# Will this change to a Trainium2 kernel pass its check?

The kernel runs 3 model parts in a row (gte, moonl, ernie) on the 8 cores of one Trainium2 chip. It is written with Tile and Bass and kept as a source tree under src/, which a build step joins into one file. The check builds it, runs it in the instruction-level simulator with the race detector on, and compares the outputs with a reference. The source before the change passes.

## The change

~~~diff
--- a/src/gte/attend.py
+++ b/src/gte/attend.py
@@ -1,4 +1,4 @@
-from concourse import mybir
+from concourse import bass, mybir
 from src.common import clock, softmax, stream
 from src.common.order import whole
 from src.gte.config import SCALE, TILE_COL, TILE_ROWS
@@ -93,7 +93,7 @@
     else:
         nc.vector.wait_ge(s.dve[3], 6)
         nc.vector.tensor_tensor(p.qz[2][0:64, :], t[0][0:64, :], t[1][0:64, :], OP.add).then_inc(s.dve[3], 1)
-def maxima(nc, c, p, a, s):
+def maxima(nc, c, p, a, s, pid):
     for n in range(10):
         if n < 9:
             rows = TILE_ROWS[n % 3]
@@ -110,6 +110,7 @@
             scaled(nc, p, a, s, 0)
     for k in range(1, 4):
         scaled(nc, p, a, s, k)
+    nc.vector.tensor_copy(p.xown[:], p.xt[:, :, bass.ds(80 * pid, 80)]).then_inc(s.dve[3], 1)
 def weights(nc, p, a, s):
     values(nc, p, a, s, 0)
     for n in range(9):
@@ -134,13 +135,13 @@
     nc.vector.wait_ge(s.act[1], 2 * k + 2)
     out = p.mix_send[h // 2][64 * (h % 2) : 64 * (h % 2) + 64].rearrange("p s i -> p (s i)")
     nc.vector.tensor_tensor(out[:, cols], a.bank(bank)[0:64, cols], p.rec[h][:, cols], OP.mult).then_inc(s.dve[2], 1)
-def run(tc, nc, c, p, a, s, loads):
+def run(tc, nc, c, p, a, s, pid, loads):
     done = {}
     with tc.tile_critical(name="gte_attend", done=done):
         stream.issue(nc, s.load, loads)
         stream.list_done(done, s.load, loads)
         matmuls(nc, c, p, a, s)
-        maxima(nc, c, p, a, s)
+        maxima(nc, c, p, a, s, pid)
         weights(nc, p, a, s)
         done[(s.pe[0], 9)] = whole(*p.qz, *p.kt, *a.pair[0:2])
         done[(s.pe[1], 9)] = whole(*p.qz, *p.kt, c.ones, *p.diag, *a.pair[0:3])
@@ -151,6 +152,7 @@
         done[(s.dve[2], 2)] = whole(p.mix_send[0])
         done[(s.dve[2], 4)] = whole(p.mix_send[1], *p.rec, a.pair[3])
         done[(s.dve[3], 7)] = whole(p.bcol, p.cst, p.csq, *p.t, p.qz[2], a.pair[3])
+        done[(s.dve[3], 8)] = whole(p.xown)
         done[(s.pool[0], 2)] = whole(p.kt[1], *p.t)
         done[(s.act[0], 9)] = whole(*p.pt, *a.pair[0:3])
         done[(s.act[1], 8)] = whole(*p.rec, a.pair[3])
--- a/src/gte/mix.py
+++ b/src/gte/mix.py
@@ -1,5 +1,5 @@
 from types import SimpleNamespace
-from concourse import bass, mybir
+from concourse import mybir
 from src.common import clock, consts, norm, stream
 from src.common.order import whole
 ACT = mybir.ActivationFunctionType
@@ -19,9 +19,6 @@
                 if mix is p.mix[1] and m == g == 0:
                     last.then_inc(s.pe[1], 1)
     return last
-def own_block(nc, p, s, pid):
-    nc.vector.tensor_copy(p.xown[:], p.xt[:, :, bass.ds(80 * pid, 80)]).then_inc(s.dve[1], 1)
-    nc.tensor.wait_ge(s.dve[1], 1)
 def piece(nc, p, s, q):
     out = p.x1_send[q][:].rearrange("p (g h) (k i) -> p h g k i", h=2, k=3)
     src = [p.x1[:, 3 * q : 3 * q + 3, 40 * h : 40 * h + 40].unsqueeze(1).broadcast_to([128, 4, 3, 40]) for h in range(2)]
@@ -29,7 +26,7 @@
     nc.scalar.copy(out[:, 1], src[1]).then_inc(s.act[1], 1)
     nc.vector.wait_ge(s.dve[0], 4 + 2 * q)
     nc.vector.tensor_copy(out[:, 0], src[0]).then_inc(s.dve[2], 1)
-def run(tc, nc, c, p, a, s, pid, loads):
+def run(tc, nc, c, p, a, s, loads):
     z = a.bank(0)[:, 0:480].rearrange("p (m r) -> p m r", m=6)
     stat = [a.bank(2)[:, 0:80], a.bank(3)[:, 0:80]]
     done = {}
@@ -37,7 +34,6 @@
         nc.sync.wait_ge(s.pe[1], 1)
         stream.issue(nc, s.load, loads)
         stream.list_done(done, s.load, loads)
-        own_block(nc, p, s, pid)
         projection(nc, c, p, a, s, z).then_inc(s.pe[0], 1)
         norm.layer_norm(nc, s, c, z, scratch(p), consts.columns(c, "gte_g_a"), consts.columns(c, "gte_b_a"), c.eps_gte[:], stat, (a.bank(1), 3, 12), p.x1, 1, 0, 0,
                         then=lambda q: piece(nc, p, s, q))
@@ -45,7 +41,6 @@
         done[(s.pe[1], 1)] = whole(p.mix[1])
         done[(s.pe[0], 3)] = whole(c.ident, c.ones, p.xown, p.wo_a, p.wo_b, *p.mix, p.zb, p.sq, *a.pair[0:2])
         done[(s.act[0], 4)] = whole(p.zb, p.c, p.sq, p.r, c.eps_gte, *a.pair[0:2])
-        done[(s.dve[1], 1)] = whole(p.xown, p.xt)
         done[(s.act[1], 1)] = whole(p.x1_send[0])
         done[(s.act[1], 2)] = whole(p.x1_send[1], p.x1)
         done[(s.dve[2], 1)] = whole(p.x1_send[0])
--- a/src/schedule.py
+++ b/src/schedule.py
@@ -37,12 +37,12 @@
     wide, keys, values = moonl_load.ffn_loads(m, ins), ernie_load.key_loads(e, ins), ernie_load.value_loads(e, ins)
     of_ernie = lambda *names: ernie_load.weight_loads(e, ins, names)
     gte_project.run(tc, nc, c, g, a, s, pid, gte_mix.loads(g, ins) + moonl_load.loads(m, ins) + gte_ffn.loads(g, ins))
-    gte_attend.run(tc, nc, c, g, a, s, wide[0:1] + moonl_load.angle_loads(m, ins))
+    gte_attend.run(tc, nc, c, g, a, s, pid, wide[0:1] + moonl_load.angle_loads(m, ins))
     for i in range(2):
         exchange.scatter(cc, i, g.mix[i][:], g.mix_send[i][:])
     moonl_load.spread_angles(tc, nc, m, s)
     consts.vector_columns(tc, nc, c, a, s)
-    gte_mix.run(tc, nc, c, g, a, s, pid, keys[0:2])
+    gte_mix.run(tc, nc, c, g, a, s, keys[0:2])
     for q in range(2):
         exchange.scatter(cc, 2 + q, g.x1_all[q][:], g.x1_send[q][:])
     moonl_load.turn_angles(tc, nc, c, m, a, s)
~~~

## Review

The change moves the copy into p.xown from src/gte/mix.py to the end of maxima in src/gte/attend.py, and swaps its increment from s.dve[1] to s.dve[3]. This read of src/gte/attend.py asks which waits on s.dve[3] stand in lines 1 to 80.

~~~text
$ cat -n src/gte/attend.py | sed -n '1,80p'
1	from concourse import mybir
2	from src.common import clock, softmax, stream
3	from src.common.order import whole
4	from src.gte.config import SCALE, TILE_COL, TILE_ROWS
5	from src.gte.project import GROUPS, angles, chunk
6	OP, ACT = mybir.AluOpType, mybir.ActivationFunctionType
7	LATE_BANK = (6, 7, 6, 4, 7, 6)
8	LATE_COUNT = (1, 2, 4, 3, 5, 6)
9	ORDER = (
10	    ("L", 0), ("L", 1), ("L", 3), ("S", 0), ("S", 1), ("S", 2), ("T", 0), ("S", 3), ("L", 2),
11	    ("T", 1), ("S", 4), ("L", 4), ("T", 2), ("S", 5), ("L", 5), ("T", 3), ("S", 6), ("M", 0),
12	    ("M", 1), ("M", 2), ("T", 4), ("S", 7), ("M", 3), ("T", 5), ("S", 8), ("M", 4), ("T", 6),
13	    ("M", 5), ("T", 7), ("M", 6), ("T", 8), ("M", 7), ("M", 8),
14	)
15	PARTS = ((0, 3, 6, slice(0, 320)), (1, 6, 7, slice(0, 320)), (2, 8, 6, slice(0, 256)), (2, 9, 7, slice(256, 320)))
16	def tile_scores(nc, p, a, s, n):
17	    h, i = n // 3, n % 3
18	    rows, col, out = TILE_ROWS[i], TILE_COL[i], a.pair[n % 2]
19	    if n >= 2:
20	        nc.tensor.wait_ge(s.dve[0], n - 1)
21	    if n == 6:
22	        nc.tensor.wait_ge(s.dve[3], 7)
23	        nc.tensor.wait_ge(s.pool[0], 2)
24	    for lo, hi in ((0, 512), (512, 640)):
25	        last = nc.tensor.matmul(out[0:rows, lo:hi], p.qz[h][:, col : col + rows], p.kt[h // 2][:, lo:hi], start=True, stop=True)
26	    last.then_inc(s.pe[0], 1)
27	def late_projection(nc, c, p, a, s, n):
28	    bank = a.bank(LATE_BANK[n])
29	    if n in (2, 4, 5):
30	        nc.tensor.wait_ge(s.dve[3], {2: 2, 4: 4, 5: 6}[n])
31	    if n < 3:
32	        chunk(nc, p, bank[:, 0:320], *GROUPS[n], 1).then_inc(s.pe[3], 1)
33	        return
34	    for j in range(2 * (n - 3), min(5, 2 * (n - 3) + 2)):
35	        out = bank[:, 256 * (j % 2) : 256 * (j % 2) + 192]
36	        for k in range(6):
37	            nc.tensor.matmul(out, p.xt[:, k, 128 * j : 128 * j + 128], p.wv[:, k, :], start=k == j % 2 == 0, stop=False, skip_group_check=True)
38	        last = nc.tensor.matmul(out, c.ones[0:1, :], p.bv[:], start=False, stop=True, skip_group_check=True)
39	    last.then_inc(s.pe[3], 1)
40	def turned_tile(a, n):
41	    rows = TILE_ROWS[n % 3]
42	    return a.pair[(2, 1, 0)[max(0, n - 6)]][:, 0 : 5 * rows].rearrange("p (j q) -> p j q", j=5)
43	def turned_scores(nc, c, p, a, s, n):
44	    h, i = n // 3, n % 3
45	    rows, out, one = TILE_ROWS[i], turned_tile(a, n), dict(stop=True, skip_group_check=True)
46	    q = slice(TILE_COL[i], TILE_COL[i] + rows)
47	    nc.tensor.wait_ge(s.dve[1], n + 1)
48	    if n == 0:
49	        nc.tensor.wait_ge(s.act[2], 1)
50	    if n < 7:
51	        nc.tensor.wait_ge(s.act[0], n)
52	    for j in range(5):
53	        nc.tensor.matmul(out[:, j], p.kt[h // 2][:, 128 * j : 128 * j + 128], p.qz[h][:, q], start=j * rows in (0, 512), **one)
54	    for blocks in ((slice(0, 4), slice(4, 5)) if rows == 128 else (slice(0, 5),)):
55	        shift = p.diag[h][:, q].unsqueeze(1).broadcast_to([128, blocks.stop - blocks.start, rows])
56	        last = nc.tensor.matmul(out[:, blocks], c.ones[:], shift, start=False, **one)
57	    last.then_inc(s.pe[1], 1)
58	def mix(nc, p, a, s, n):
59	    h, i = n // 3, n % 3
60	    q = slice(TILE_COL[i], TILE_COL[i] + TILE_ROWS[i])
61	    if n == 0:
62	        nc.tensor.wait_ge(s.act[2], 3)
63	    if n in (6, 8):
64	        nc.tensor.wait_ge(s.dve[2], n // 2 - 2)
65	    nc.tensor.wait_ge(s.act[0], n + 1)
66	    for j in range(5):
67	        last = nc.tensor.matmul(a.bank(7 if n == 8 else 6 + h % 2)[:, q], p.va[:, j, h, :], p.pt[h][:, j, q], start=j == 0, stop=True, skip_group_check=True)
68	    last.then_inc(s.pe[2], 1)
69	def matmuls(nc, c, p, a, s):
70	    for what, n in ORDER:
71	        if what == "S":
72	            tile_scores(nc, p, a, s, n)
73	        elif what == "L":
74	            late_projection(nc, c, p, a, s, n)
75	        elif what == "T":
76	            turned_scores(nc, c, p, a, s, n)
77	        else:
78	            mix(nc, p, a, s, n)
79	    clock.keep(nc, c, a.bank(5), 13)
80	def late_turn(nc, p, a, s, g):
~~~

Lines 21 to 30 show tensor waits on s.dve[3] up to 7; lines 1 to 80 did not show the increments or what follows on the vector engine. This read of the rest asks for those, and what the ends of the block promise for s.dve[3].

~~~text
$ cat -n src/gte/attend.py | sed -n '80,159p'
80	def late_turn(nc, p, a, s, g):
81	    stt = nc.vector.scalar_tensor_tensor
82	    what, cols = GROUPS[g]
83	    (b, cs), third = angles(p, what), a.bank(LATE_BANK[g])[:, 0:320]
84	    t = p.t[2 * (g % 2) : 2 * (g % 2) + 2]
85	    nc.vector.wait_ge(s.pe[3], LATE_COUNT[g])
86	    if g == 2:
87	        nc.vector.wait_ge(s.pool[0], 1)
88	    stt(t[0][0:64, :], third[0:64], b[0:64, 1:2], cs[0:64, 0, cols], OP.add, OP.mult).then_inc(s.dve[3], 1)
89	    stt(t[1][0:64, :], third[64:128], b[64:128, 1:2], cs[64:128, 1, cols], OP.add, OP.mult).then_inc(s.dve[3], 1)
90	    if what == "k":
91	        nc.gpsimd.wait_ge(s.dve[3], 2 * g + 2)
92	        nc.gpsimd.tensor_tensor(p.kt[1][0:64, cols], t[0][0:64, :], t[1][0:64, :], OP.add).then_inc(s.pool[0], 1)
93	    else:
94	        nc.vector.wait_ge(s.dve[3], 6)
95	        nc.vector.tensor_tensor(p.qz[2][0:64, :], t[0][0:64, :], t[1][0:64, :], OP.add).then_inc(s.dve[3], 1)
96	def maxima(nc, c, p, a, s):
97	    for n in range(10):
98	        if n < 9:
99	            rows = TILE_ROWS[n % 3]
100	            nc.vector.wait_ge(s.pe[0], n + 1)
101	            softmax.minus_max(nc, p.negm[0:rows, n : n + 1], a.pair[n % 2][0:rows, 0:640]).then_inc(s.dve[0], 1)
102	        if n >= 1:
103	            h, i = (n - 1) // 3, (n - 1) % 3
104	            nc.vector.wait_ge(s.dve[0], n)
105	            out = p.diag[h][:, TILE_COL[i] : TILE_COL[i] + TILE_ROWS[i]]
106	            softmax.on_diagonal(nc, out, c.ident[:, 0 : TILE_ROWS[i]], p.negm[:, n - 1 : n]).then_inc(s.dve[1], 1)
107	        if 1 <= n <= 3:
108	            late_turn(nc, p, a, s, n - 1)
109	        if n == 8:
110	            scaled(nc, p, a, s, 0)
111	    for k in range(1, 4):
112	        scaled(nc, p, a, s, k)
113	def weights(nc, p, a, s):
114	    values(nc, p, a, s, 0)
115	    for n in range(9):
116	        h, i = n // 3, n % 3
117	        nc.scalar.wait_ge(s.pe[1], n + 1)
118	        out = p.pt[h][:, :, TILE_COL[i] : TILE_COL[i] + TILE_ROWS[i]]
119	        nc.scalar.activation(out, turned_tile(a, n), ACT.Exp, scale=SCALE).then_inc(s.act[0], 1)
120	        if n in (1, 2):
121	            values(nc, p, a, s, n)
122	        for k in ((0,) if n == 4 else (1,) if n == 6 else (2, 3) if n == 8 else ()):
123	            h, tiles, bank, cols = PARTS[k]
124	            nc.scalar.wait_ge(s.pe[2], tiles)
125	            softmax.inverse(nc, s.act[1], p.rec[h][:, cols], a.bank(bank)[64:128, cols], 2 * k + 1)
126	def values(nc, p, a, s, n):
127	    j = 2 * n
128	    tiles = min(2, 5 - j)
129	    nc.scalar.wait_ge(s.pe[3], LATE_COUNT[n + 3])
130	    src = a.bank(LATE_BANK[n + 3])[:, 0 : 256 * tiles].rearrange("p (j n) -> p j n", j=tiles)[:, :, 0:192].rearrange("p j (h e) -> p j h e", h=3)
131	    nc.scalar.copy(p.va[:, j : j + tiles, :, 0:64], src).then_inc(s.act[2], 1)
132	def scaled(nc, p, a, s, k):
133	    h, _, bank, cols = PARTS[k]
134	    nc.vector.wait_ge(s.act[1], 2 * k + 2)
135	    out = p.mix_send[h // 2][64 * (h % 2) : 64 * (h % 2) + 64].rearrange("p s i -> p (s i)")
136	    nc.vector.tensor_tensor(out[:, cols], a.bank(bank)[0:64, cols], p.rec[h][:, cols], OP.mult).then_inc(s.dve[2], 1)
137	def run(tc, nc, c, p, a, s, loads):
138	    done = {}
139	    with tc.tile_critical(name="gte_attend", done=done):
140	        stream.issue(nc, s.load, loads)
141	        stream.list_done(done, s.load, loads)
142	        matmuls(nc, c, p, a, s)
143	        maxima(nc, c, p, a, s)
144	        weights(nc, p, a, s)
145	        done[(s.pe[0], 9)] = whole(*p.qz, *p.kt, *a.pair[0:2])
146	        done[(s.pe[1], 9)] = whole(*p.qz, *p.kt, c.ones, *p.diag, *a.pair[0:3])
147	        done[(s.pe[2], 9)] = whole(p.va, *p.pt, a.pair[3])
148	        done[(s.pe[3], 6)] = whole(p.wk, p.wq, p.wv, p.xt, p.xq, p.bv, *a.pair[2:4])
149	        done[(s.dve[0], 9)] = whole(p.negm, *a.pair[0:2])
150	        done[(s.dve[1], 9)] = whole(c.ident, p.negm, *p.diag)
151	        done[(s.dve[2], 2)] = whole(p.mix_send[0])
152	        done[(s.dve[2], 4)] = whole(p.mix_send[1], *p.rec, a.pair[3])
153	        done[(s.dve[3], 7)] = whole(p.bcol, p.cst, p.csq, *p.t, p.qz[2], a.pair[3])
154	        done[(s.pool[0], 2)] = whole(p.kt[1], *p.t)
155	        done[(s.act[0], 9)] = whole(*p.pt, *a.pair[0:3])
156	        done[(s.act[1], 8)] = whole(*p.rec, a.pair[3])
157	        done[(s.act[2], 3)] = whole(p.va, *a.pair[2:4])
~~~

Line 153 releases s.dve[3] at 7 for other tiles, and the new line releases 8 for p.xown only, while p.xt stands at line 148 under s.pe[3] at 6, a tensor count. This read of src/gte/mix.py asks how p.xown and p.xt were used and released after the old copy.

~~~text
$ cat -n src/gte/mix.py | sed -n '1,75p'
1	from types import SimpleNamespace
2	from concourse import bass, mybir
3	from src.common import clock, consts, norm, stream
4	from src.common.order import whole
5	ACT = mybir.ActivationFunctionType
6	def loads(p, ins):
7	    by_group = ins["gte_w_o"][:].rearrange("(g f) n -> f g n", g=4)
8	    return [(p.wo_a, p.wo_a[:], by_group[0:128]), (p.wo_b, p.wo_b[:], by_group[128:192])]
9	def scratch(p):
10	    return SimpleNamespace(zb=p.zb, c=p.c, sq=p.sq, r=p.r, n=p.n)
11	def projection(nc, c, p, a, s, z):
12	    flat = dict(stop=True, skip_group_check=True)
13	    clock.keep(nc, c, a.bank(1), 1)
14	    nc.tensor.matmul(z.rearrange("p m i -> p (m i)"), c.ident[:], p.xown[:].rearrange("p k i -> p (k i)"), start=True, **flat)
15	    for w, mix in ((p.wo_a, p.mix[0]), (p.wo_b, p.mix[1])):
16	        for m in range(6):
17	            for g in range(4):
18	                last = nc.tensor.matmul(z[:, m, :], w[:, g, 128 * m : 128 * m + 128], mix[:, 2 * g : 2 * g + 2, :], start=False, **flat)
19	                if mix is p.mix[1] and m == g == 0:
20	                    last.then_inc(s.pe[1], 1)
21	    return last
22	def own_block(nc, p, s, pid):
23	    nc.vector.tensor_copy(p.xown[:], p.xt[:, :, bass.ds(80 * pid, 80)]).then_inc(s.dve[1], 1)
24	    nc.tensor.wait_ge(s.dve[1], 1)
25	def piece(nc, p, s, q):
26	    out = p.x1_send[q][:].rearrange("p (g h) (k i) -> p h g k i", h=2, k=3)
27	    src = [p.x1[:, 3 * q : 3 * q + 3, 40 * h : 40 * h + 40].unsqueeze(1).broadcast_to([128, 4, 3, 40]) for h in range(2)]
28	    nc.scalar.wait_ge(s.dve[0], 4 + 2 * q)
29	    nc.scalar.copy(out[:, 1], src[1]).then_inc(s.act[1], 1)
30	    nc.vector.wait_ge(s.dve[0], 4 + 2 * q)
31	    nc.vector.tensor_copy(out[:, 0], src[0]).then_inc(s.dve[2], 1)
32	def run(tc, nc, c, p, a, s, pid, loads):
33	    z = a.bank(0)[:, 0:480].rearrange("p (m r) -> p m r", m=6)
34	    stat = [a.bank(2)[:, 0:80], a.bank(3)[:, 0:80]]
35	    done = {}
36	    with tc.tile_critical(name="gte_mix", done=done):
37	        nc.sync.wait_ge(s.pe[1], 1)
38	        stream.issue(nc, s.load, loads)
39	        stream.list_done(done, s.load, loads)
40	        own_block(nc, p, s, pid)
41	        projection(nc, c, p, a, s, z).then_inc(s.pe[0], 1)
42	        norm.layer_norm(nc, s, c, z, scratch(p), consts.columns(c, "gte_g_a"), consts.columns(c, "gte_b_a"), c.eps_gte[:], stat, (a.bank(1), 3, 12), p.x1, 1, 0, 0,
43	                        then=lambda q: piece(nc, p, s, q))
44	        nc.scalar.preload_act_table(ACT.Gelu_apprx_tanh)
45	        done[(s.pe[1], 1)] = whole(p.mix[1])
46	        done[(s.pe[0], 3)] = whole(c.ident, c.ones, p.xown, p.wo_a, p.wo_b, *p.mix, p.zb, p.sq, *a.pair[0:2])
47	        done[(s.act[0], 4)] = whole(p.zb, p.c, p.sq, p.r, c.eps_gte, *a.pair[0:2])
48	        done[(s.dve[1], 1)] = whole(p.xown, p.xt)
49	        done[(s.act[1], 1)] = whole(p.x1_send[0])
50	        done[(s.act[1], 2)] = whole(p.x1_send[1], p.x1)
51	        done[(s.dve[2], 1)] = whole(p.x1_send[0])
52	        done[(s.dve[2], 2)] = whole(p.x1_send[1], p.x1)
53	        done[(s.dve[0], 6)] = whole(p.zb, p.n, p.c, p.r, p.x1, c.cols, *a.pair[0:2])
~~~

The hazards open so far are four: bytes under p.xown shared with a tile live during gte_attend, bytes under p.xt reused before the copy has read them, an unordered read of p.xown by a later engine, and counts on s.dve[1] and s.dve[3]. Where does src/ name xown and xt?

~~~text
$ grep -rnE 'xown|\bxt\b' src
src/gte/mix.py:14:    nc.tensor.matmul(z.rearrange("p m i -> p (m i)"), c.ident[:], p.xown[:].rearrange("p k i -> p (k i)"), start=True, **flat)
src/gte/mix.py:23:    nc.vector.tensor_copy(p.xown[:], p.xt[:, :, bass.ds(80 * pid, 80)]).then_inc(s.dve[1], 1)
src/gte/mix.py:46:        done[(s.pe[0], 3)] = whole(c.ident, c.ones, p.xown, p.wo_a, p.wo_b, *p.mix, p.zb, p.sq, *a.pair[0:2])
src/gte/mix.py:48:        done[(s.dve[1], 1)] = whole(p.xown, p.xt)
src/gte/project.py:8:    w, x = (p.wk, p.xt) if what == "k" else (p.wq, p.xq)
src/gte/project.py:89:        done[(s.pe[0], 3)] = whole(p.wk, p.wq, p.xt, p.xq, *a.pair[0:2])
src/gte/rows.py:33:        out, src = own_order(t, p.xt[:]), split(t, bank)
src/gte/rows.py:53:    nc.vector.tensor_copy(p.xq[:].rearrange("p k (s i) -> p k s i", i=40), half(p.xt[:], pid)).then_inc(s.dve[1], 1)
src/gte/rows.py:73:        done[(s.act[0], 2)] = whole(p.xt, a.pair[1], a.pair[0])
src/gte/rows.py:74:        done[(s.dve[0], 3)] = whole(p.xt, *a.pair[0:3])
src/gte/plan.py:16:    p.xt = a.at("kv", 10880, "gte_xt", [128, 6, 640])
src/gte/plan.py:27:    p.xown = a.at("kv", 34592, "gte_xown", [128, 6, 80])
src/gte/attend.py:37:            nc.tensor.matmul(out, p.xt[:, k, 128 * j : 128 * j + 128], p.wv[:, k, :], start=k == j % 2 == 0, stop=False, skip_group_check=True)
src/gte/attend.py:148:        done[(s.pe[3], 6)] = whole(p.wk, p.wq, p.wv, p.xt, p.xq, p.bv, *a.pair[2:4])
~~~

The grep showed every xown and xt in src/, with p.xt placed in kv at 10880 and p.xown in kv at 34592 by src/gte/plan.py lines 16 and 27. Which tiles, those of other models included, does src/ place in the same region kv, and at which offsets?

~~~text
$ grep -rnE 'at\("kv"|"kv"' src
src/gte/plan.py:13:    p.rows = a.at("kv", 0, "gte_rows", [128, 5, 768])
src/gte/plan.py:14:    p.cs = a.at("kv", 7680, "gte_cs", [128, 2, 5, 32])
src/gte/plan.py:15:    p.cs4 = a.at("kv", 8320, "gte_cs4", [128, 2, 5, 128])
src/gte/plan.py:16:    p.xt = a.at("kv", 10880, "gte_xt", [128, 6, 640])
src/gte/plan.py:17:    p.xq = a.at("kv", 18560, "gte_xq", [128, 6, 320])
src/gte/plan.py:18:    p.cst = a.at("kv", 22400, "gte_cst", [128, 2, 640])
src/gte/plan.py:19:    p.csq = a.at("kv", 24960, "gte_csq", [128, 2, 320])
src/gte/plan.py:20:    p.kt = [a.at("kv", 26240 + 1280 * i, f"gte_kt{i}", [128, 640]) for i in range(2)]
src/gte/plan.py:21:    p.va = a.at("kv", 28800, "gte_va", [128, 5, 3, 128])
src/gte/plan.py:22:    p.brow = a.at("kv", 32640, "gte_brow", [1, 2, 256])
src/gte/plan.py:23:    p.bv = a.at("kv", 33664, "gte_bv", [1, 192])
src/gte/plan.py:24:    p.bcol = a.at("kv", 34048, "gte_bcol", [128, 4], F32)
src/gte/plan.py:25:    p.swap = a.at("kv", 34080, "gte_swap", [128, 128])
src/gte/plan.py:27:    p.xown = a.at("kv", 34592, "gte_xown", [128, 6, 80])
src/ernie/plan.py:12:    p.v = a.at("kv", 0, "ernie_v", [128, 6, 11, 128])
src/ernie/plan.py:13:    p.kt = a.at("kv", 16896, "ernie_kt", [128, 6, 1408])
src/ernie/plan.py:14:    p.k = [a.at("kv", 2816 * u, f"ernie_k{u}", [128, 11, 128]) for u in range(6)]
src/moonl/load.py:7:    return [stream.whole_weight(w, ins["moonl_w_" + n]) for w, n in ((p.wkv, "kv"), (p.wq, "q"), (p.lift, "lift"))]
src/common/arena.py:7:    "kv": (110848, 35584),
~~~

Lines 13 to 27 of src/gte/plan.py put p.xown at 34592, past gte_swap at 34080, and src/ernie/plan.py lines 12 to 14 put ernie tiles over p.xt. The read of src/schedule.py asks what stands between gte_attend and gte_mix and where ernie tiles are first written.

~~~text
$ cat -n src/schedule.py | sed -n '1,80p'
1	from src.common import consts, exchange, sems, turn
2	from src.common.arena import Arena
3	from src.ernie import attend as ernie_attend
4	from src.ernie import enter as ernie_enter
5	from src.ernie import ffn as ernie_ffn
6	from src.ernie import finish as ernie_finish
7	from src.ernie import load as ernie_load
8	from src.ernie import mix as ernie_mix
9	from src.ernie import plan as ernie_plan
10	from src.gte import attend as gte_attend
11	from src.gte import ffn as gte_ffn
12	from src.gte import finish as gte_finish
13	from src.gte import mix as gte_mix
14	from src.gte import plan as gte_plan
15	from src.gte import project as gte_project
16	from src.gte import rows as gte_rows
17	from src.moonl import attend as moonl_attend
18	from src.moonl import enter as moonl_enter
19	from src.moonl import ffn as moonl_ffn
20	from src.moonl import finish as moonl_finish
21	from src.moonl import load as moonl_load
22	from src.moonl import mix as moonl_mix
23	from src.moonl import plan as moonl_plan
24	from src.moonl import project as moonl_project
25	def run(tc, ins, outs):
26	    nc = tc.nc
27	    a, s = Arena(nc), sems.alloc(tc)
28	    c, g, m, e = consts.place(a), gte_plan.place(a), moonl_plan.place(a), ernie_plan.place(a)
29	    landing = [t[:] for t in (*g.mix, *g.x1_all, *g.y_all, g.y0_all, *m.h_all, m.lk_all, m.mix, *m.h2_all, *m.y_all, m.y1_all, e.x_all, e.q_all, e.mix_all, e.z, e.y_all)]
30	    with tc.manual_schedule(), exchange.opened(tc, landing, 26) as cc:
31	        program(tc, nc, ins, outs, cc, a, s, c, g, m, e)
32	def program(tc, nc, ins, outs, cc, a, s, c, g, m, e):
33	    pid, rank = nc.vector.partition_id(), nc.sync.partition_id()
34	    nc.scalar.preload_act_table_set("natural_log_exp_and_others")
35	    gte_rows.run(tc, nc, c, g, a, s, ins, pid, consts.loads(c, ins) + ernie_load.angle_loads(e, ins))
36	    consts.masks(tc, nc, c, s)
37	    wide, keys, values = moonl_load.ffn_loads(m, ins), ernie_load.key_loads(e, ins), ernie_load.value_loads(e, ins)
38	    of_ernie = lambda *names: ernie_load.weight_loads(e, ins, names)
39	    gte_project.run(tc, nc, c, g, a, s, pid, gte_mix.loads(g, ins) + moonl_load.loads(m, ins) + gte_ffn.loads(g, ins))
40	    gte_attend.run(tc, nc, c, g, a, s, wide[0:1] + moonl_load.angle_loads(m, ins))
41	    for i in range(2):
42	        exchange.scatter(cc, i, g.mix[i][:], g.mix_send[i][:])
43	    moonl_load.spread_angles(tc, nc, m, s)
44	    consts.vector_columns(tc, nc, c, a, s)
45	    gte_mix.run(tc, nc, c, g, a, s, pid, keys[0:2])
46	    for q in range(2):
47	        exchange.scatter(cc, 2 + q, g.x1_all[q][:], g.x1_send[q][:])
48	    moonl_load.turn_angles(tc, nc, c, m, a, s)
49	    moonl_load.pack(tc, nc, c, m, s)
50	    gte_ffn.run(tc, nc, c, g, a, s, moonl_load.mix_loads(m, ins) + keys[2:5])
51	    for q in range(3):
52	        exchange.scatter(cc, 4 + q, g.y_all[q][:], g.y_send[q][:])
53	    ernie_load.turn_keys(tc, nc, c, e, a, s, (0, 1))
54	    gte_finish.run(tc, nc, c, g, a, s, wide[1:2] + of_ernie("k", "v") + keys[5:6])
55	    moonl_enter.run(tc, nc, c, m, a, s, g.y0, pid)
56	    for q in range(2):
57	        exchange.gather(cc, 7 + q, m.h_all[q][:], m.h[q][:].rearrange("p k i -> p (k i)"))
58	    exchange.gather(cc, 9, m.lk_all[:], m.lk[:].rearrange("p k i -> p (k i)"))
59	    turn.rows(tc, nc, c, a, s, "gte_out_rows", g.y0, g.y0_rows)
60	    moonl_project.pads(tc, nc, m, s)
61	    moonl_project.run(tc, nc, c, m, a, s, wide[2:4] + of_ernie("q"))
62	    exchange.credit(cc, 22)
63	    exchange.to_first(tc, cc, 10, g.y0_all[:], g.y0_rows[:])
64	    moonl_attend.run(tc, nc, c, m, a, s, [])
65	    exchange.scatter(cc, 11, m.mix[:], m.mix_send[:])
66	    ernie_load.turn_keys(tc, nc, c, e, a, s, (2, 3))
67	    moonl_mix.run(tc, nc, c, m, a, s, g.y0, values[0:2] + of_ernie("o"))
68	    for q in range(2):
69	        exchange.scatter(cc, 12 + q, m.h2_all[q][:], m.h2_send[q][:])
70	    ernie_load.turn_keys(tc, nc, c, e, a, s, (4, 5))
71	    moonl_ffn.run(tc, nc, c, m, a, s, values[2:6] + of_ernie("gate", "up", "down"))
72	    for q in range(4):
73	        exchange.scatter(cc, 14 + q, m.y_all[q][:], m.y_send[q][:])
74	    ernie_load.build_turn(tc, nc, c, e, a, s)
75	    moonl_finish.run(tc, nc, c, m, a, s, e.x_send)
76	    exchange.gather(cc, 18, e.x_all[:], e.x_send[:])
77	    turn.rows(tc, nc, c, a, s, "moonl_out_rows", m.y1, m.y1_rows)
78	    ernie_enter.run(tc, nc, c, e, a, s, pid)
79	    gte_finish.store(nc, g, outs[0], rank)
80	    exchange.scatter(cc, 24, e.q_all[:], e.q_send[:])
~~~

schedule.py runs exchange.scatter, spread_angles and vector_columns between the two blocks. Both blocks hand done to tile_critical and fill in its keys at their ends, and s.dve[1] counts from 1 in gte_mix though gte_attend releases it at 9. Which page of docs/ speaks of tile_critical and done?

~~~text
$ grep -rnE 'tile_critical|done=' docs
(library or docs, not printed)
~~~

The grep pointed to docs/trainium-docs/programming-models/02-tile.md lines 118 to 160. Does that page say what happens to p.xt when a release key misses one of its readers, and how counts on shared semaphores carry over?

~~~text
$ cat -n docs/trainium-docs/programming-models/02-tile.md | sed -n '114,172p'
(library or docs, not printed)
~~~

The key of p.xt in gte_attend is s.pe[3] at 6, which does not count the new copy. Which engine issues the loads in src/common/stream.py?

~~~text
$ grep -rnE . src/common/stream.py
1:RING = 8
2:def issue(nc, ring, loads):
3:    for i, (_, dst, src) in enumerate(loads):
4:        if i >= RING:
5:            nc.sync.wait_ge(*there(ring, i - RING))
6:        nc.sync.dma_start(out=dst, in_=src).then_inc(ring[i % RING], 16)
7:def there(ring, i):
8:    return ring[i % RING], 16 * (i // RING + 1)
9:def list_done(done, ring, loads):
10:    for i, (t, _, _) in enumerate(loads):
11:        done.setdefault(there(ring, i), []).append(t[:])
12:def by_rows(w):
13:    return w.rearrange("(c p) n -> p c n", p=128)
14:def whole_weight(t, w):
15:    return t, t[:], by_rows(w[:])
16:def small(nc, sem, loads):
17:    for _, dst, src in loads:
18:        nc.scalar.dma_start(out=dst, in_=src).then_inc(sem, 16)
~~~

stream.py line 6 issues loads on nc.sync. The kv grep put ernie_k3 to k5, at 2816 times u, over p.xt. Which tiles does key_loads in src/ernie/load.py write, in which order, and do other lines there write kv bytes by another engine?

~~~text
$ cat -n src/ernie/load.py | sed -n '1,60p'
1	from concourse import mybir
2	from src.common import stream
3	from src.common.order import whole
4	OP = mybir.AluOpType
5	def angle_loads(p, ins):
6	    return [(p.cs, p.cs[i : i + 1, :], ins["ernie_" + n][:]) for i, n in enumerate(("cos", "sin"))]
7	def of_sequence(cache, u):
8	    return cache[u, 0].rearrange("(p j) e -> p j e", p=128)
9	def key_loads(p, ins):
10	    return [(p.k[u], p.k[u][:], of_sequence(ins["ernie_k_past"], u)) for u in range(6)]
11	def value_loads(p, ins):
12	    return [(p.v, p.v[:, u], of_sequence(ins["ernie_v_past"], u)) for u in range(6)]
13	def weight_loads(p, ins, names):
14	    by_name = dict(q=p.wq, k=p.wk, v=p.wv, o=p.wo, gate=p.gate, up=p.up, down=p.down)
15	    return [stream.whole_weight(by_name[n], ins["ernie_w_" + n]) for n in names]
16	def build_turn(tc, nc, c, p, a, s):
17	    bank, done = a.bank_bf(7), {}
18	    with tc.tile_critical(name="ernie_turn", done=done):
19	        pairs = p.cs2[:].rearrange("p (i two) -> p i two", two=2)
20	        for side in range(2):
21	            last = nc.vector.tensor_copy(pairs[:, :, side], p.cs[:])
22	        last.then_inc(s.dve[0], 1)
23	        nc.tensor.wait_ge(s.dve[0], 1)
24	        nc.tensor.transpose(bank[:, 0:2], p.cs2[:], c.ident[0:2, 0:2]).then_inc(s.pe[0], 1)
25	        nc.vector.wait_ge(s.pe[0], 1)
26	        nc.vector.tensor_copy(p.cols[:], bank[:, 0:2]).then_inc(s.dve[0], 1)
27	        nc.vector.wait_ge(s.dve[0], 2)
28	        nc.vector.tensor_scalar(p.turn_a[:], c.swap_signed[:], p.cols[:, 1:2], None, OP.mult).then_inc(s.dve[0], 1)
29	        nc.vector.wait_ge(s.dve[0], 3)
30	        nc.vector.scalar_tensor_tensor(c.turn[:], c.ident[:], p.cols[:, 0:1], p.turn_a[:], OP.mult, OP.add).then_inc(s.dve[0], 1)
31	        done[(s.pe[0], 1)] = whole(p.cs2, c.ident, a.pair[3])
32	        done[(s.dve[0], 4)] = whole(p.cs, p.cs2, p.cols, p.turn_a, c.swap_signed, c.ident, c.turn, a.pair[3])
33	def turn_keys(tc, nc, c, p, a, s, seqs):
34	    done, n = {}, len(seqs)
35	    with tc.tile_critical(name="ernie_keys", done=done):
36	        for i, u in enumerate(seqs):
37	            both = a.pair[2 + i % 2][:].bitcast(p.kt.dtype)
38	            if i >= 2:
39	                nc.tensor.wait_ge((s.dve[0], s.act[0])[i % 2], i // 2)
40	            for j in range(11):
41	                last = nc.tensor.transpose(both[:, 128 * j : 128 * j + 128], p.k[u][:, j, :], c.ident[:])
42	            last.then_inc(s.pe[0], 1)
43	            if i % 2:
44	                nc.scalar.wait_ge(s.pe[0], i + 1)
45	                nc.scalar.copy(p.kt[:, u, :], both[:, 0:1408]).then_inc(s.act[0], 1)
46	            else:
47	                nc.vector.wait_ge(s.pe[0], i + 1)
48	                nc.vector.tensor_copy(p.kt[:, u, :], both[:, 0:1408]).then_inc(s.dve[0], 1)
49	        done[(s.pe[0], n)] = whole(*(p.k[u] for u in seqs), c.ident, *a.pair[2 : 2 + min(2, n)])
50	        done[(s.dve[0], (n + 1) // 2)] = whole(p.kt, a.pair[2])
51	        if n > 1:
52	            done[(s.act[0], n // 2)] = whole(p.kt, a.pair[3])
~~~

Lines 88 to 95 of src/gte/attend.py add three increments to s.dve[3] for a q group and two for a k group, so the total of 7 rests on GROUPS. What is GROUPS in src/gte/project.py?

~~~text
$ cat -n src/gte/project.py | sed -n '1,60p'
1	from concourse import mybir
2	from src.common import stream
3	from src.common.order import whole
4	from src.gte.rows import half, swap_halves
5	OP, ACT = mybir.AluOpType, mybir.ActivationFunctionType
6	GROUPS = (("k", slice(0, 320)), ("k", slice(320, 640)), ("q", slice(0, 320)))
7	def chunk(nc, p, out, what, cols, m):
8	    w, x = (p.wk, p.xt) if what == "k" else (p.wq, p.xq)
9	    for k in range(6):
10	        last = nc.tensor.matmul(out, w[:, k, 128 * m : 128 * m + 128], x[:, k, cols], start=k == 0, stop=k == 5)
11	    return last
12	def angles(p, what):
13	    return (p.bcol[:, 2:4], p.cst) if what == "k" else (p.bcol[:, 0:2], p.csq)
14	def pack(nc, c, p, s):
15	    for copy in swap_halves(nc.vector, p.brow[:]) + swap_halves(nc.vector, p.wk[:]):
16	        copy.then_inc(s.dve[3], 1)
17	    view = lambda t: t[:].rearrange("p (h two e) -> p h two e", two=2, e=32)
18	    for side in range(2):
19	        nc.gpsimd.tensor_copy(view(p.swap)[:, :, side, :], view(c.ident)[:, :, 1 - side, :]).then_inc(s.pool[2], 1)
20	    for copy in swap_halves(nc.gpsimd, p.wq[:]):
21	        copy.then_inc(s.pool[2], 1)
22	def biases(nc, c, p, a, s):
23	    nc.tensor.wait_ge(s.dve[3], 2)
24	    for m in range(4):
25	        row = p.brow[:, m // 2, 128 * (m % 2) : 128 * (m % 2) + 128]
26	        last = nc.tensor.matmul(a.bank(7)[:, m : m + 1], row, c.ones[0:1, 0:1], start=m == 0, stop=True, skip_group_check=True)
27	    last.then_inc(s.pe[1], 1)
28	    nc.vector.wait_ge(s.pe[1], 1)
29	    nc.vector.tensor_copy(p.bcol[:], a.bank(7)[:, 0:4]).then_inc(s.dve[2], 1)
30	def turn_angles(nc, c, p, a, s):
31	    for i in range(2):
32	        bank = a.bank_bf(5 + i)[:, 0:640]
33	        for t in range(5):
34	            last = nc.tensor.transpose(bank[:, 128 * t : 128 * t + 128], p.cs4[:, i, t, :], c.ident[:])
35	        last.then_inc(s.pe[2], 1)
36	        out = p.cst[:, i : i + 1, :].rearrange("p o (s i) -> p o s i", i=80)
37	        nc.scalar.wait_ge(s.pe[2], 1 + i)
38	        nc.scalar.copy(out[:, 0, :, 64:80], bank[:, 0:128].rearrange("p (s i) -> p s i", i=16)).then_inc(s.act[0], 1)
39	        nc.scalar.copy(out[:, 0, :, 0:64], bank[:, 128:640].rearrange("p (s i) -> p s i", i=64)).then_inc(s.act[0], 1)
40	def rounded(nc, p, a, s, g):
41	    nc.scalar.wait_ge(s.pe[0], g + 1)
42	    if g == 0:
43	        nc.scalar.wait_ge(s.dve[2], 1)
44	    nc.scalar.activation(p.qk[g][:], a.bank(g)[:, 0:320], ACT.Identity, bias=angles(p, GROUPS[g][0])[0][:, 0:1]).then_inc(s.act[2], 1)
45	def exchanged(nc, p, a, s, g):
46	    nc.tensor.wait_ge(s.act[2], g + 1)
47	    if g == 0:
48	        nc.tensor.wait_ge(s.pool[2], 2)
49	    if g == 2:
50	        nc.tensor.wait_ge(s.act[0], 2)
51	    nc.tensor.matmul(a.bank(3 + g)[:, 0:320], p.swap[:], p.qk[g][:], start=True, stop=True).then_inc(s.pe[3], 1)
52	def turns(nc, p, a, s, pid):
53	    nc.vector.wait_ge(s.act[0], 4)
54	    for g, (what, cols) in enumerate(GROUPS):
55	        cs, t = angles(p, what)[1], p.t[2 * (g % 2) : 2 * (g % 2) + 2]
56	        if g == 2:
57	            nc.vector.tensor_copy(p.csq[:].rearrange("p k (s i) -> p k s i", i=40), half(p.cst[:], pid)).then_inc(s.dve[2], 1)
58	            nc.vector.wait_ge(s.dve[2], 2)
59	            nc.vector.wait_ge(s.pool[0], 1)
60	        nc.vector.wait_ge(s.act[2], g + 1)
~~~

GROUPS has two k groups and one q group, so s.dve[3] gets 2+2+2+1=7 before the copy and 8 with it. Loads over p.xt are on nc.sync behind line 37 of src/gte/mix.py if no other writer exists. Do the loads of src/gte/ffn.py go through stream.issue on nc.sync?

~~~text
$ cat -n src/gte/ffn.py | sed -n '1,50p'
1	from concourse import mybir
2	from src.common import clock, feed, stream
3	from src.common.order import whole
4	FEED = feed.Feed((128,) * 6, contraction=3, outputs=6, rows=320, activation=mybir.ActivationFunctionType.Gelu_apprx_tanh)
5	def loads(p, ins):
6	    return [stream.whole_weight(w, ins["gte_w_" + n]) for w, n in ((p.gate, "gate"), (p.up, "up"), (p.down, "down"))]
7	def run(tc, nc, c, p, a, s, loads):
8	    done = {}
9	    with tc.tile_critical(name="gte_ffn", done=done):
10	        clock.keep(nc, c, a.bank(4), 5)
11	        nc.sync.wait_ge(s.pe[2], 1)
12	        stream.issue(nc, s.load, loads)
13	        stream.list_done(done, s.load, loads)
14	        feed.hidden(nc, p, a, s, FEED, p.x1_all)
15	        nc.scalar.preload_act_table_set("natural_log_exp_and_others")
16	        feed.parts(nc, p, a, s, FEED)
17	        feed.list_done(done, p, a, s, FEED, p.x1_all)
18	        done[(s.pe[1], FEED.outputs)] += whole(c.ones)
~~~

What does the check say of the changed kernel, given that the p.xt release without a key for the moved copy is the risk that weighs most?

## Verdict

1. The change moves the vector copy from p.xt into p.xown to the end of maxima in gte_attend, counted on s.dve[3] instead of s.dve[1].
2. Memory: p.xown lies in kv at 34592; ernie_kt ends at 16896+6*1408*2=33792 and gte_swap at 34080+128*2=34336, so no kv tile shares its bytes.
3. Reader: own_block made tensor wait. Now done lists p.xown under s.dve[3] at 8, so Tile makes the matmul at mix.py line 14 wait for it.
4. Counts: late_turn adds 2+2+3=7, the copy the eighth, all on vector. The wait for 7 at attend.py line 22 precedes the mixes, act[1] at 8 and so the copy. Total and largest listed value are both 8. gte_mix drops its increment, wait and key of s.dve[1] together; Tile counts from each entry.
5. Heaviest risk: p.xt is listed under s.pe[3] at 6 only, which does not cover the copy. Its next writers are ernie_k3 to k5 and ernie_kt for u=0. The key loads run on nc.sync, behind mix.py line 37, whose s.pe[1] increment follows the matmul that waited for the copy. The kt write at load.py lines 47 and 48 follows tensor work on keys loaded there. The gap is ordered anyway.
6. Blocking: the copy ends vector's list after scaled; nothing ahead waits for it. Residual: scatter's internals were not read. Likely passes.

Forecast: passes.

## The check

~~~text
tile_stack_gte_moonl_ernie.py: 38 modules, 1696 lines
Relative error of output 0 in the simulator: 4.545e-03
Relative error of output 1 in the simulator: 7.542e-03
Relative error of output 2 in the simulator: 9.207e-03
1 passed
~~~

## What the pass rests on

The check passed with relative errors up to 9.207e-03. The choice that weighs most is the release of p.xown at 8, one more than the seven vector counts of late_turn. How long is the tensor work that src/common/clock.py puts between vector_columns and the matmul that reads p.xown?

~~~text
$ grep -rnE . src/common/clock.py
1:def keep(nc, c, bank, n):
2:    wide = c.ones[:].unsqueeze(1).broadcast_to([128, 4, 128])
3:    for _ in range(n):
4:        last = nc.tensor.matmul(bank, c.ones[:], wide, start=True, stop=True)
5:    return last
~~~

Where does src/gte/attend.py now list s.dve[3] and p.xown?

~~~text
$ grep -rnE 'xown|s\.dve\[3\], [78]' src/gte
src/gte/mix.py:14:    nc.tensor.matmul(z.rearrange("p m i -> p (m i)"), c.ident[:], p.xown[:].rearrange("p k i -> p (k i)"), start=True, **flat)
src/gte/mix.py:42:        done[(s.pe[0], 3)] = whole(c.ident, c.ones, p.xown, p.wo_a, p.wo_b, *p.mix, p.zb, p.sq, *a.pair[0:2])
src/gte/plan.py:27:    p.xown = a.at("kv", 34592, "gte_xown", [128, 6, 80])
src/gte/attend.py:22:        nc.tensor.wait_ge(s.dve[3], 7)
src/gte/attend.py:113:    nc.vector.tensor_copy(p.xown[:], p.xt[:, :, bass.ds(80 * pid, 80)]).then_inc(s.dve[3], 1)
src/gte/attend.py:154:        done[(s.dve[3], 7)] = whole(p.bcol, p.cst, p.csq, *p.t, p.qz[2], a.pair[3])
src/gte/attend.py:155:        done[(s.dve[3], 8)] = whole(p.xown)
~~~

Between vector_columns and the reader of p.xown the tensor queue has one 512-column matmul from clock.py line 4, and attend.py lines 154 and 155 show the two keys. What does the check say when p.xown is released at 7, with the count of 8 kept so that the semaphore totals stay true?

The key s.dve[3] at 8 makes the matmul at line 14 of src/gte/mix.py wait for the moved copy, since own_block and its wait are gone. Released at 7, p.xown counts as finished after late_turn, before the copy has run. The vector_columns transpose then orders tensor only behind the last scaled, through the pair 3 key of s.dve[2] at 4, and the copy stands after that on vector. The matmul should read p.xown with nothing ordering it after the write, so the race detector should likely report RaceCondition.

~~~diff
--- a/src/gte/attend.py
+++ b/src/gte/attend.py
@@ -152,7 +152,8 @@
         done[(s.dve[2], 2)] = whole(p.mix_send[0])
         done[(s.dve[2], 4)] = whole(p.mix_send[1], *p.rec, a.pair[3])
         done[(s.dve[3], 7)] = whole(p.bcol, p.cst, p.csq, *p.t, p.qz[2], a.pair[3])
-        done[(s.dve[3], 8)] = whole(p.xown)
+        done[(s.dve[3], 7)] += whole(p.xown)
+        done[(s.dve[3], 8)] = []
         done[(s.pool[0], 2)] = whole(p.kt[1], *p.t)
         done[(s.act[0], 9)] = whole(*p.pt, *a.pair[0:3])
         done[(s.act[1], 8)] = whole(*p.rec, a.pair[3])
~~~

The build should accept the patch, and the run should likely stop with a RaceCondition of the race detector between the vector write of gte_xown and the tensor read of it in gte_mix.

~~~text
tile_stack_gte_moonl_ernie.py: 38 modules, 1697 lines
E   concourse.bass_interp.WorkerRaceCondition: Worker process crashed during simulation: 1 (exit code 1), 2 (exit code 1), 3 (exit code 1), 4 (exit code 1), 5 (exit code 1), 6 (exit code 1), 7 (exit code 1), 8 (exit code 1)
E   Worker 1 raised bass_rust.RaceCondition: Single-core race (core 0)
E   READ(timed_kernel/gte_xown_132) without proper synchronization with prior op WRITE(timed_kernel/gte_xown_132) which is DVE instruction #53, but this READ is only synchronized with DVE instructions through #52.
E   Prior Instruction I-862 : DVE TensorCopy out=[dt.bfloat16@timed_kernel/gte_xown_132_set:[[480, 128], [1, 480]]] in=[dt.bfloat16@timed_kernel/gte_xt_118_set:R[DVE_tmp_5380][[3840, 128], [640, 6], [1, 80]]]  update:S[dve3]++1 layer=timed_kernel
E   Current Instruction I-947 :  PE Matmult out=[dt.float32@pair0_set:[[1024, 128], [1, 480]]] in=[dt.bfloat16@timed_kernel/gte_xown_132_set:[[480, 128], [1, 480]], dt.bfloat16@timed_kernel/ident_94_set:[[128, 128], [1, 128]]] start_tensor_calc=True stop_tensor_calc=True tile_size=(128, 128) tile_position=(0, 0)  layer=timed_kernel
E   Prior WRITE AP: PhysicalAccessPattern(ap=[[480, 128], [1, 480]], offset=0, dtype=dt.bfloat16, dynamic_ap_info=None, memref='timed_kernel/gte_xown_132', memsetref='timed_kernel/gte_xown_132_set', shape_register=None, bass_ap=None)
E   Current READ AP: PhysicalAccessPattern(ap=[[480, 128], [1, 480]], offset=0, dtype=dt.bfloat16, dynamic_ap_info=None, memref='timed_kernel/gte_xown_132', memsetref='timed_kernel/gte_xown_132_set', shape_register=None, bass_ap=None)
E   Shadow view of prior WRITE:507
E   Shadow view of current READ:507
E   Prior Instruction Traceback:
E     File "test_sim_stack_gte_moonl_ernie.py", line 1161, in test_tile_stack_gte_moonl_ernie
E       _rtest()
E     File "test_sim_stack_gte_moonl_ernie.py", line 867, in test_tile_stack_gte_moonl_ernie
E       _ret = tile_stack_gte_moonl_ernie_kernel(tc, ins, outs)
E     File "src/main.py:8, in tile_stack_gte_moonl_ernie_kernel
E       schedule__run(tc, ins, outs)
E     File "src/schedule.py:31, in schedule__run
E       schedule__program(tc, nc, ins, outs, cc, a, s, c, g, m, e)
E     File "src/schedule.py:40, in schedule__program
E       gte_attend__run(tc, nc, c, g, a, s, pid, wide[0:1] + moonl_load__angle_loads(m, ins))
E     File "src/gte/attend.py:144, in gte_attend__run
E       gte_attend__maxima(nc, c, p, a, s, pid)
E     File "src/gte/attend.py:113, in gte_attend__maxima
E       nc.vector.tensor_copy(p.xown[:], p.xt[:, :, gte_attend__bass.ds(80 * pid, 80)]).then_inc(s.dve[3], 1)
E   Current Instruction Traceback:
E     File "test_sim_stack_gte_moonl_ernie.py", line 1161, in test_tile_stack_gte_moonl_ernie
E       _rtest()
E     File "test_sim_stack_gte_moonl_ernie.py", line 867, in test_tile_stack_gte_moonl_ernie
E       _ret = tile_stack_gte_moonl_ernie_kernel(tc, ins, outs)
E     File "src/main.py:8, in tile_stack_gte_moonl_ernie_kernel
E       schedule__run(tc, ins, outs)
E     File "src/schedule.py:31, in schedule__run
E       schedule__program(tc, nc, ins, outs, cc, a, s, c, g, m, e)
E     File "src/schedule.py:45, in schedule__program
E       gte_mix__run(tc, nc, c, g, a, s, keys[0:2])
E     File "src/gte/mix.py:37, in gte_mix__run
E       gte_mix__projection(nc, c, p, a, s, z).then_inc(s.pe[0], 1)
E     File "src/gte/mix.py:14, in gte_mix__projection
E       nc.tensor.matmul(z.rearrange("p m i -> p (m i)"), c.ident[:], p.xown[:].rearrange("p k i -> p (k i)"), start=True, **flat)
E   caused by RuntimeError: in instruction I-947: OpDebugInfo(OpDebugInfoData { op_name: None, tensorizer_id: None, filename: Some("tile_stack_gte_moonl_ernie.py"), lineno: Some(1024), bass_funcname: Some("gte_mix__projection"), kernel_name: Some("test_tile_stack_gte_moonl_ernie:timed_kernel"), 
E   (The other workers' errors are in this exception's `raised`, and on stderr.)
1 failed
~~~

## Why

In src/gte/attend.py the moved copy into p.xown raises s.dve[3] from 7 to 8, and done lists p.xown at 8, which stands in for the removed own_block wait before the matmul at line 14 of src/gte/mix.py. The changed kernel passed. With p.xown listed at 7 and the count of 8 kept, worker 1 raised RaceCondition: the matmul was synchronized with DVE instructions through #52, and the copy is #53. The runs do not isolate the order of the copy's read of p.xt against later writes over its bytes; the key of p.xt, s.pe[3] at 6, counts tensor work and not the copy. In these runs the read of p.xown held where it waited for the count that the copy itself raises, and failed where p.xown was listed at a count reached before the copy.

Read before the verdict: src/gte/attend.py:1-80, src/gte/attend.py:80-159, src/gte/mix.py:1-75, src/schedule.py:1-80, docs/trainium-docs/programming-models/02-tile.md:114-172, src/ernie/load.py:1-60, src/gte/project.py:1-60, src/gte/ffn.py:1-50.
